# Will this change to a Trainium2 kernel pass its check?

The kernel runs 3 model parts in a row (cnx2, whispe, mpt1b) on the 8 cores of one Trainium2 chip. It is written with Tile and Bass and kept as a source tree under src/, which a build step joins into one file. The check builds it, runs it in the instruction-level simulator with the race detector on, and compares the outputs with a reference. The source before the change passes.

## The change

~~~diff
--- a/src/cnx2/conv.py
+++ b/src/cnx2/conv.py
@@ -14,7 +14,7 @@
             marks = {}
             for j in range(TAPS):
                 out, tap = t["diag"][:, k * TAPS + j, :], t["cols1"][:, COL_TAPS + j * 8 + k:COL_TAPS + j * 8 + k + 1]
-                if j < 4:
+                if j < 4 - k % 2:
                     marks[0] = dve.mark(nc.vector.tensor_scalar_mul(out, ident[:], tap))
                 elif j < 6:
                     marks[1] = act.mark(nc.scalar.activation(out, ident[:], ACT.Copy, scale=tap))
@@ -28,7 +28,7 @@
             ps = bank[:]
             for k in range(4):
                 at = (4 * half + k) * 128
-                m = nc.tensor.matmul(ps[:, k * WINDOW:(k + 1) * WINDOW], t["xw"][:, at:at + 128], t["move"][:, :], start=True, stop=True)
+                m = nc.tensor.matmul(ps[:, k * WINDOW:(k + 1) * WINDOW], t["xw"][:, at:at + 128], t["move"][:124, :], start=True, stop=True)
             m = pe.mark(m)
             lane, copy = ((act, nc.scalar.copy), (dve, nc.vector.tensor_copy))[half]
             lane.wait(m)
--- a/src/cnx2/plan.py
+++ b/src/cnx2/plan.py
@@ -9,7 +9,7 @@
     "xT0": ("s1", 0, [128, 4, 102], BF), "xT1": ("s1", 832, [128, 4, 102], BF), "z1": ("s1", 1664, [96, 1024], BF),
     "hs1a": ("s1", 3712, [128, 4, 96], BF), "hs1b": ("s1", 4480, [128, 4, 96], BF),
     "xr1": ("s1", 5248, [96, 1024], BF), "ls1": ("s1", 7296, [128, 1024], BF),
-    "rows1": ("s1", 9344, [72, 128], BF), "move": ("s1", 9600, [124, 102], BF), "move32": ("s1", 11040, [124, 102], F32),
+    "rows1": ("s1", 9344, [72, 128], BF), "move": ("s1", 9600, [128, 102], BF), "move32": ("s1", 11040, [128, 102], F32),
     "junk1": ("s1", 9856, [128, 384], BF),
     "st1": ("s1", 10624, [96, 2, 6], F32), "mv1": ("s1", 10688, [96, 2], F32), "rs1": ("s1", 10720, [96, 1], F32),
     "nm1": ("s1", 10752, [96, 1], F32), "sq1": ("s1", 10784, [128, 8], F32), "size1": ("s1", 10816, [128, 4], F32),
--- a/src/common/consts.py
+++ b/src/common/consts.py
@@ -16,8 +16,8 @@
     "brows": ("const", 4576, [128, 1024], BF), "power": ("const", 6624, [128, 2], F32),
 }
 def window_table():
-    r, i, j = np.arange(8)[:, None, None], np.arange(124)[None, :, None], np.arange(102)[None, None, :]
-    return (92 * r + i == 96 * r - 3 + j).astype(np.float32)
+    r, i, j = np.arange(8)[:, None, None], np.arange(128)[None, :, None], np.arange(102)[None, None, :]
+    return ((92 * r + i == 96 * r - 3 + j) & (i < 124)).astype(np.float32)
 def identities(nc, t):
     make_identity(nc, t["ident"][:])
     nc.vector.memset(t["ones"][:], 1.0)
--- a/src/common/warm.py
+++ b/src/common/warm.py
@@ -1,7 +1,7 @@
-def warm(g, n, bank, data):
+def warm(g, n, bank, data, by="ident"):
     t, L, nc = g.t, g.lanes, g.nc
     with L.section(f"warm{L.pe.n}") as done:
         for i in range(n):
-            m = nc.tensor.matmul(bank[:], t["ident"][:], data[:, 0, :512], start=True, stop=True)
-        done(L.pe.mark(m), t["ident"], data, bank)
+            m = nc.tensor.matmul(bank[:], t[by][:], data[:, :512] if len(data.shape) == 2 else data[:, 0, :512], start=True, stop=True)
+        done(L.pe.mark(m), t[by], data, bank)
 
--- a/src/schedule.py
+++ b/src/schedule.py
@@ -28,7 +28,9 @@
     nc, t, st = g.nc, g.t, g.stream
     st.issue("load.window", load1.window(g))
     st.issue("load.vectors1", load1.vectors(g), queue=nc.scalar)
+    act_table(g, ACT.Gelu_apprx_tanh)
     consts.identities(nc, t)
+    warm(g, 8, g.banks[5], t["brows"], by="ones")
     st.issue("load.up1", load1.up_weights(g))
     g.K, g.V = load3.cache(g, "K"), load3.cache(g, "V")
     g.wo2, g.mlp2, g.w3 = load2.out_weights(g), load2.mlp(g), load3.weights(g)
@@ -41,7 +43,7 @@
         flip(g, c, (b[3 + c % 2 * 2], b[4 + c % 2 * 2]))
     columns(g, "2", t["rows2"], config2.N_COLS, b[7], t["cols2"])
     warm(g, 4, b[7], t["wup1a"])
-    st.issue("load.down1", load1.down_weights(g) + g.K[3:5] + load1.residual(g) + load2.qkv_weights(g) + g.wo2[:1], after=[t["h1b"]])
+    st.issue("load.down1", load1.down_weights(g) + g.K[3:5] + load1.residual(g) + load2.qkv_weights(g), after=[t["h1b"]])
     consts.selections(g.nc, t)
     fold(g)
     up(g)
@@ -55,7 +57,7 @@
         down(g, c)
         send(g, c)
     down(g, 3)
-    st.issue("load.V1", g.V[1:2], after=[t["yr12"]])
+    st.issue("load.V1", g.V[1:2] + g.wo2[:1], after=[t["yr12"]])
     merge(g, False)
 def enter_whispe(g):
     t, b, st = g.t, g.banks, g.stream
@@ -71,12 +73,12 @@
     warm(g, 6, b[7], t["wdn1"])
     st.issue("load.o2", g.wo2[1:] + g.mlp2[:1] + load3.vectors(g), after=[t["h2b"]])
     qkv(g)
-    g.root.collect("y0", t["y0"], 4)
 def first_rows(g):
     t, b, st = g.t, g.banks, g.stream
     scores, biggest, soft, weigh, value, keep = (
         (lambda q, f=f: f(g, q)) for f in (attend.scores, attend.biggest, attend.soft, attend.weigh, attend.value, attend.keep))
     scores(0), biggest(0), soft(0), scores(1), scores(2), weigh(0), biggest(1), value(0), keep(0)
+    g.root.collect("y0", t["y0"], 4)
     st.issue("load.w3", g.mlp2[1:] + g.w3, after=[t["rmixA"]])
     soft(1), biggest(2), scores(3)
     for q in range(1, 7):
@@ -91,8 +93,8 @@
             keep(q - 2)
         if q == 4:
             oproj(g, True, b[0])
+    pair_norm(g, "_A", b[0][:], t["zA"], b[0], config2.EPS, keep=t["x2A"])
     act_table(g, ACT.Gelu_apprx_tanh)
-    pair_norm(g, "_A", b[0][:], t["zA"], b[0], config2.EPS, keep=t["x2A"])
     weigh(7), value(6), keep(5)
     to_channels(g, "whispe.chanA", t["zA"], (b[0], b[3]), (t["hAa"], t["hAb"]), (t["cols2"], config2.COL_GM), config2.COL_BM)
     value(7), keep(6), keep(7)
@@ -101,9 +103,9 @@
     columns(g, "3", t["rows3"], 16, b[3], t["cols3"])
     qkv3.slope_bias(g)
     clear_weights(g)
+    oproj(g, False, b[4])
     mlp_first.owned(g, b[0])
     st.issue("load.V", g.V[2:] + load3.out_weights(g), after=[t["rsA"]])
-    oproj(g, False, b[4])
     pair_norm(g, "_B", b[4][:], t["zB"], b[4], config2.EPS, keep=t["x2B"])
     to_channels(g, "whispe.chanB", t["zB"], b[5:7], (t["hsBa"], t["hsBb"]), (t["cols2"], config2.COL_GM), config2.COL_BM)
     for c in "ab":
@@ -112,29 +114,29 @@
 def next_token(g):
     t, b = g.t, g.banks
     pair_norm(g, "_3", t["y1A"][:], t["z3"], t["y1A"], config3.EPS)
-    act_table(g, ACT.Exp)
     qkv3.channels(g, b[1:3])
     qkv3.qkv(g, b[0], b[3])
-    scores(g, b[1], b[2])
-    mix(g, b[0], b[3], b[6])
-    g.root.collect("y0B", t["y0B"], 4)
-    act_table(g, ACT.Gelu_apprx_tanh)
     mlp.up(g, 0, b[4])
     mlp.up(g, 1, b[5])
-    out3.residual(g, b[1:3])
+    act_table(g, ACT.Exp)
+    scores(g, b[1], b[2])
+    act_table(g, ACT.Gelu_apprx_tanh)
+    mlp.up(g, 2, b[4])
+    mix(g, b[0], b[3], b[6])
+    mlp.up(g, 3, b[5])
+    mlp.down(g, 0, (b[2], b[4]))
+    mlp.down(g, 1, (b[5], b[7]))
+    out3.residual(g, (b[1], b[3]))
     out3.project(g, b[0])
-    mlp.up(g, 2, b[4])
-    mlp.up(g, 3, b[5])
+    mlp.down(g, 2, (b[2], b[4]))
+    mlp.down(g, 3, (b[5], b[7]))
+    out3.finish(g)
+    g.root.collect("y0B", t["y0B"], 4)
     g.root.store("y0", g.outs[0])
-    g.root.store("y0B", g.outs[0])
-    out3.finish(g)
-    mlp.down(g, 0, b[3:5])
-    mlp.down(g, 1, b[5:7])
-    mlp.down(g, 2, b[3:5])
-    mlp.down(g, 3, b[5:7])
     for c in range(2):
         mlp.total(g, c, b[c])
         g.root.store(f"y1{c}", g.outs[1])
+    g.root.store("y0B", g.outs[0])
 def act_table(g, func):
     with g.lanes.section(f"table.{func.name}"):
         g.lanes.act.mark(g.nc.scalar.preload_act_table(func))
--- a/src/whispe/attend.py
+++ b/src/whispe/attend.py
@@ -54,7 +54,7 @@
         dst = t["mixT"][:, 4 * (q % 2):4 * (q % 2) + 4, q // 2, :]
         done(L.dve.mark(nc.vector.tensor_scalar(dst, out[:, :64].rearrange("p (r i) -> p r i", i=16), bias, None, ALU.add)), t["mixT"], out, t["cols2"])
     if q == 0:
-        g.ex.gather(t["rmixA"][:], t["mixA"][:], "R p q -> S p R q")
+        g.ex.gather(t["rmixA"][:], t["mixA"][:], "R p q -> S p R q", alone=True)
     if q == 7:
         g.ex.scatter(t["rmix"][:], t["mixT"][:].rearrange("p s t i -> p (s t i)"), "R p (S c) -> S p R c")
 
~~~

## Review

The diff widens the tiles move and move32 in src/cnx2/plan.py from 124 to 128 partitions, while conv.py now slices move to 124 rows. Starting from that hunk: which tiles of the s1 region share byte columns with move at 9600 and move32 at 11040?

~~~text
$ cat -n src/cnx2/plan.py | sed -n '1,50p'
1	from src.cnx2.config import CHUNKS
2	from src.common.consts import BF, F32
3	PLAN = {
4	    "wup1a": ("wa", 0, [128, 4, 512], BF), "wup1b": ("wa", 4096, [128, 4, 512], BF), "wdn1": ("wa", 8192, [128, 4, 1024], BF),
5	    "xw": ("hd", 0, [124, 1024], BF), "hid1a": ("hd", 2048, [128, 4, 384], BF), "hid1b": ("hd", 5120, [128, 4, 384], BF),
6	    "diag": ("d", 0, [128, 56, 128], BF),
7	    **{f"{n}1{c}": (region, 2048 * tiles[0], [128, len(tiles), 1024], BF) for n, region in (("yp", "d"), ("yr", "yr")) for c, tiles in enumerate(CHUNKS)},
8	    "h1a": ("h1", 0, [128, 8, 4, 96], BF), "h1b": ("h1", 6144, [128, 8, 4, 96], BF),
9	    "xT0": ("s1", 0, [128, 4, 102], BF), "xT1": ("s1", 832, [128, 4, 102], BF), "z1": ("s1", 1664, [96, 1024], BF),
10	    "hs1a": ("s1", 3712, [128, 4, 96], BF), "hs1b": ("s1", 4480, [128, 4, 96], BF),
11	    "xr1": ("s1", 5248, [96, 1024], BF), "ls1": ("s1", 7296, [128, 1024], BF),
12	    "rows1": ("s1", 9344, [72, 128], BF), "move": ("s1", 9600, [124, 102], BF), "move32": ("s1", 11040, [124, 102], F32),
13	    "junk1": ("s1", 9856, [128, 384], BF),
14	    "st1": ("s1", 10624, [96, 2, 6], F32), "mv1": ("s1", 10688, [96, 2], F32), "rs1": ("s1", 10720, [96, 1], F32),
15	    "nm1": ("s1", 10752, [96, 1], F32), "sq1": ("s1", 10784, [128, 8], F32), "size1": ("s1", 10816, [128, 4], F32),
16	    "part1": ("s1", 10848, [128, 1], F32), "allp1": ("s1", 10880, [128, 8], F32), "tot1": ("s1", 10912, [128, 4], F32),
17	    "inv1": ("s1", 10944, [128, 1], F32), "sc1": ("s1", 10976, [128, 4], F32), "gs1": ("s1", 11008, [128, 4], F32),
18	    "y0": ("s2", 0, [128, 512], BF), "y0B": ("s2", 1024, [64, 512], BF),
19	}
20	ARRIVALS = ("h1a", "h1b", "allp1", "yr10", "yr11", "yr12", "yr13")
~~~

The lines show that move ends at 9600+102*2=9804, below junk1 at 9856, and move32 at 11040 lies above gs1 (11008+4*4=11024), so inside this plan neither shares bytes. Following move, move32, window_table and the s1 region from the diff: who fills the two tiles, with how many rows, and which other plans place tiles in s1?

~~~text
$ grep -rnE 'move32|"move"|window_table|"s1"|"xw"|alone|act_table|def region|REGIONS' src
src/mpt1b/plan.py:10:    "z3": ("s1", 0, [128, 512], BF),
src/mpt1b/plan.py:11:    "h3la": ("s1", 1024, [128, 4, 64], BF), "h3lb": ("s1", 1536, [128, 4, 64], BF), "h3ha": ("s1", 2048, [128, 4, 64], BF), "h3hb": ("s1", 2560, [128, 4, 64], BF),
src/mpt1b/plan.py:12:    "qT3": ("s1", 3072, [128, 128], BF), "prod3": ("s1", 3328, [128, 128], F32), "vT3": ("s1", 3840, [128, 128], F32),
src/mpt1b/plan.py:13:    "S3": ("s1", 4352, [128, 128], F32), "T3": ("s1", 4864, [128, 129], F32), "P3": ("s1", 5408, [128, 128], BF),
src/mpt1b/plan.py:14:    "D3": ("s1", 5920, [128, 128], BF), "mix3": ("s1", 6176, [128, 128], BF), "pT3": ("s1", 11584, [128, 2, 64, 2], BF),
src/mpt1b/plan.py:15:    "o3": ("s1", 6432, [128, 128], BF), "y1r": ("s1", 6944, [128, 1024], BF), "y2": ("s1", 8992, [128, 1024], BF),
src/mpt1b/plan.py:16:    "rows3": ("s1", 11264, [16, 128], BF), "mx3": ("s1", 11520, [128, 1], F32), "sm3": ("s1", 11552, [128, 1], F32),
src/main.py:32:            pid=nc.sync.partition_id(), moves=nc.inline_tensor(consts.window_table(), name="moves"),
src/cnx2/plan.py:5:    "xw": ("hd", 0, [124, 1024], BF), "hid1a": ("hd", 2048, [128, 4, 384], BF), "hid1b": ("hd", 5120, [128, 4, 384], BF),
src/cnx2/plan.py:9:    "xT0": ("s1", 0, [128, 4, 102], BF), "xT1": ("s1", 832, [128, 4, 102], BF), "z1": ("s1", 1664, [96, 1024], BF),
src/cnx2/plan.py:10:    "hs1a": ("s1", 3712, [128, 4, 96], BF), "hs1b": ("s1", 4480, [128, 4, 96], BF),
src/cnx2/plan.py:11:    "xr1": ("s1", 5248, [96, 1024], BF), "ls1": ("s1", 7296, [128, 1024], BF),
src/cnx2/plan.py:12:    "rows1": ("s1", 9344, [72, 128], BF), "move": ("s1", 9600, [124, 102], BF), "move32": ("s1", 11040, [124, 102], F32),
src/cnx2/plan.py:13:    "junk1": ("s1", 9856, [128, 384], BF),
src/cnx2/plan.py:14:    "st1": ("s1", 10624, [96, 2, 6], F32), "mv1": ("s1", 10688, [96, 2], F32), "rs1": ("s1", 10720, [96, 1], F32),
src/cnx2/plan.py:15:    "nm1": ("s1", 10752, [96, 1], F32), "sq1": ("s1", 10784, [128, 8], F32), "size1": ("s1", 10816, [128, 4], F32),
src/cnx2/plan.py:16:    "part1": ("s1", 10848, [128, 1], F32), "allp1": ("s1", 10880, [128, 8], F32), "tot1": ("s1", 10912, [128, 4], F32),
src/cnx2/plan.py:17:    "inv1": ("s1", 10944, [128, 1], F32), "sc1": ("s1", 10976, [128, 4], F32), "gs1": ("s1", 11008, [128, 4], F32),
src/cnx2/conv.py:25:        pe.wait(dve.mark(nc.vector.tensor_copy(t["move"][:, :], t["move32"][:, :])))
src/cnx2/conv.py:31:                m = nc.tensor.matmul(ps[:, k * WINDOW:(k + 1) * WINDOW], t["xw"][:, at:at + 128], t["move"][:, :], start=True, stop=True)
src/cnx2/conv.py:44:        done((pe, pe.n), ident, t["diag"], t["xw"], t["move"], t["rows1"], b[0], b[6], b[7])
src/cnx2/conv.py:46:        done((dve, dve.n), ident, t["cols1"], t["diag"], t["move"], t["move32"], t["xT1"], b[6], b[7])
src/cnx2/load.py:4:    return [(t["move32"], [(t["move32"][:, :], g.moves[bass.ds(pid, 1), :, :].rearrange("a i j -> (a i) j"))]),
src/cnx2/load.py:5:            (t["xw"], [(t["xw"][0:112, :], x[bass.ds(pid * 92, 112), :]), (t["xw"][112:124, :], x[bass.ds(pid * 92 + 112, 12), :])])]
src/schedule.py:53:    act_table(g, ACT.Exp)
src/schedule.py:65:        g.ex.gather(t["h2" + c][:], t["hs2" + c][:], "R p k c -> S p k R c", alone=(c == "b"))
src/schedule.py:94:    act_table(g, ACT.Gelu_apprx_tanh)
src/schedule.py:115:    act_table(g, ACT.Exp)
src/schedule.py:121:    act_table(g, ACT.Gelu_apprx_tanh)
src/schedule.py:138:def act_table(g, func):
src/schedule.py:140:        g.lanes.act.mark(g.nc.scalar.preload_act_table(func))
src/common/arena.py:3:REGIONS, _at = {}, 0
src/common/arena.py:14:    ("s1", 12544),
src/common/arena.py:17:    REGIONS[_name] = (_at, _bytes)
src/common/arena.py:30:        start, room = REGIONS[region]
src/common/consts.py:18:def window_table():
src/common/exchange.py:8:    def _send(self, dst, src, alone=False, **how):
src/common/exchange.py:11:        self.cc.wait_inc(sem, inc, acquire=[dst], block_collective=alone)
src/common/exchange.py:12:    def gather(self, dst, src, pattern, sizes=None, alone=False):
src/common/exchange.py:13:        self._send(dst, src, alone, repeat=pattern, sizes=sizes)
(41 lines in all)
~~~

The grep answers in part: src/cnx2/load.py:4 fills move32 whole from g.moves and src/mpt1b/plan.py:10-16 also lies in s1, where rows3 (11264 to 11520) shares bytes with move32 (11040 to 11448). Following src/common/arena.py from those hits: how does it place the tiles of region s1, and does it show how a later tile waits for an earlier one on its bytes?

~~~text
$ grep -rnE . src/common/arena.py
1:from concourse import mybir
2:SIZE = 212480
3:REGIONS, _at = {}, 0
4:for _name, _bytes in (
5:    ("const", 8192),
6:    ("wa", 16384),
7:    ("wb", 38912),
8:    ("ks", 32768),
9:    ("kt", 32768),
10:    ("d", 14336),
11:    ("h1", 12288),
12:    ("hd", 8192),
13:    ("yr", 12288),
14:    ("s1", 12544),
15:    ("s2", 23808),
16:):
17:    REGIONS[_name] = (_at, _bytes)
18:    _at += _bytes
19:assert _at <= SIZE, _at
20:class Arena:
21:    def __init__(self, nc, stack):
22:        self.nc = nc
23:        stack.enter_context(nc.sbuf_tensor("arena", [128, SIZE], mybir.dt.uint8))
24:        self.base = nc.sbuf_base - SIZE
25:        self.banks = [stack.enter_context(nc.psum_tensor(f"bank{i}", [128, 512], mybir.dt.float32)) for i in range(8)]
26:    def place(self, name, region, at, shape, dtype):
27:        size = mybir.dt.size(dtype)
28:        for n in shape[1:]:
29:            size *= n
30:        start, room = REGIONS[region]
31:        assert at % 32 == 0 and at + size <= room, (name, at, size, room)
32:        return self.nc.alloc_sbuf_tensor_at(name, shape, dtype, offset=self.base + start + at)
33:    def place_all(self, plan):
34:        return {n: self.place(n, *where) for n, where in plan.items()}
~~~

The diff reorders src/schedule.py heavily. Which order of loads, sections and collects stands in the first 80 lines of the source before the change?

~~~text
$ cat -n src/schedule.py | sed -n '1,80p'
1	from src.cnx2 import load as load1
2	from src.cnx2.conv import conv
3	from src.cnx2.down import down, send
4	from src.cnx2.fold import fold
5	from src.cnx2.grn import scale, sizes
6	from src.cnx2.merge import merge
7	from src.cnx2.norm import norm
8	from src.cnx2.up import up
9	from src.common import consts
10	from src.common.consts import ACT
11	from src.common.norm import pair_norm
12	from src.common.transpose import columns, to_channels
13	from src.common.warm import warm
14	from src.mpt1b import config as config3, load as load3, out as out3, qkv as qkv3
15	from src.mpt1b.cache import flip
16	from src.mpt1b.mix import clear_weights, mix
17	from src.mpt1b.scores import scores
18	from src.whispe import attend, config as config2, load as load2, mlp, mlp_first
19	from src.whispe.oproj import oproj
20	from src.whispe.qkv import qkv
21	def run(g):
22	    begin(g)
23	    layer_1(g)
24	    enter_whispe(g)
25	    first_rows(g)
26	    next_token(g)
27	def begin(g):
28	    nc, t, st = g.nc, g.t, g.stream
29	    st.issue("load.window", load1.window(g))
30	    st.issue("load.vectors1", load1.vectors(g), queue=nc.scalar)
31	    consts.identities(nc, t)
32	    st.issue("load.up1", load1.up_weights(g))
33	    g.K, g.V = load3.cache(g, "K"), load3.cache(g, "V")
34	    g.wo2, g.mlp2, g.w3 = load2.out_weights(g), load2.mlp(g), load3.weights(g)
35	    st.issue("load.K0", g.K[:3] + load2.vectors(g) + load2.bias_rows(g))
36	def layer_1(g):
37	    t, b, st = g.t, g.banks, g.stream
38	    conv(g)
39	    norm(g)
40	    for c in range(3):
41	        flip(g, c, (b[3 + c % 2 * 2], b[4 + c % 2 * 2]))
42	    columns(g, "2", t["rows2"], config2.N_COLS, b[7], t["cols2"])
43	    warm(g, 4, b[7], t["wup1a"])
44	    st.issue("load.down1", load1.down_weights(g) + g.K[3:5] + load1.residual(g) + load2.qkv_weights(g) + g.wo2[:1], after=[t["h1b"]])
45	    consts.selections(g.nc, t)
46	    fold(g)
47	    up(g)
48	    sizes(g)
49	    flip(g, 3, (b[3], b[4]))
50	    flip(g, 4, (b[5], b[6]))
51	    st.issue("load.K5", g.K[5:] + g.V[:1], after=[t["allp1"]])
52	    scale(g)
53	    act_table(g, ACT.Exp)
54	    for c in range(3):
55	        down(g, c)
56	        send(g, c)
57	    down(g, 3)
58	    st.issue("load.V1", g.V[1:2], after=[t["yr12"]])
59	    merge(g, False)
60	def enter_whispe(g):
61	    t, b, st = g.t, g.banks, g.stream
62	    pair_norm(g, "_2", b[6][:], t["z2"], b[6], config2.EPS, keep=t["y0"])
63	    to_channels(g, "whispe.enter", t["z2"], b[3:5], (t["hs2a"], t["hs2b"]), (t["cols2"], config2.COL_GA), config2.COL_BA)
64	    for c in "ab":
65	        g.ex.gather(t["h2" + c][:], t["hs2" + c][:], "R p k c -> S p k R c", alone=(c == "b"))
66	    for h in range(2):
67	        g.ex.gather(t["yA"][:, h, :], t["y0"][64 * h:64 * h + 16, :], "R i c -> S (R i) c")
68	    send(g, 3)
69	    for c in range(5, 8):
70	        flip(g, c, (b[3 + c % 2 * 2], b[4 + c % 2 * 2]))
71	    warm(g, 6, b[7], t["wdn1"])
72	    st.issue("load.o2", g.wo2[1:] + g.mlp2[:1] + load3.vectors(g), after=[t["h2b"]])
73	    qkv(g)
74	    g.root.collect("y0", t["y0"], 4)
75	def first_rows(g):
76	    t, b, st = g.t, g.banks, g.stream
77	    scores, biggest, soft, weigh, value, keep = (
78	        (lambda q, f=f: f(g, q)) for f in (attend.scores, attend.biggest, attend.soft, attend.weigh, attend.value, attend.keep))
79	    scores(0), biggest(0), soft(0), scores(1), scores(2), weigh(0), biggest(1), value(0), keep(0)
80	    st.issue("load.w3", g.mlp2[1:] + g.w3, after=[t["rmixA"]])
~~~

arena.py:26-34 places the tiles of region s1 at fixed offsets; how a later tile there waits for an earlier one these lines do not show. alone is block_collective (exchange.py:11). The diff also puts warm on brows and ones right after identities, before load.K0 with bias_rows (schedule.py:35). Following consts.py: what writes ones, ident and brows there?

~~~text
$ cat -n src/common/consts.py | sed -n '1,60p'
1	import numpy as np
2	from concourse import mybir
3	from concourse.masks import make_identity
4	BF = mybir.dt.bfloat16
5	F32 = mybir.dt.float32
6	ALU = mybir.AluOpType
7	ACT = mybir.ActivationFunctionType
8	AX = mybir.AxisListType
9	PLAN = {
10	    "ident": ("const", 0, [128, 128], BF), "ident32": ("const", 256, [128, 128], F32), "ones": ("const", 768, [128, 128], BF),
11	    "mean4096": ("const", 1024, [128, 128], F32), "pick": ("const", 1536, [128, 4, 64], BF),
12	    "sel": ("const", 2560, [128, 6, 64], BF), "eps": ("const", 3328, [128, 2], F32),     "selrow": ("const", 3392, [128, 2, 128], BF), "ones32": ("const", 3904, [128, 1], F32), "row32": ("const", 6656, [1, 128], F32),
13	    "halves": ("const", 7200, [128, 2, 16], BF), "mod16": ("const", 7296, [128, 16], F32), "eps8": ("const", 7360, [1, 8], F32),
14	    "cols1": ("const", 3936, [128, 72], F32), "cols2": ("const", 4224, [128, 48], F32), "cols3": ("const", 4416, [128, 16], F32),
15	    "bias3": ("const", 4480, [128, 2], F32), "dist3": ("const", 4512, [128, 1], F32), "slope3": ("const", 4544, [128, 2], BF),
16	    "brows": ("const", 4576, [128, 1024], BF), "power": ("const", 6624, [128, 2], F32),
17	}
18	def window_table():
19	    r, i, j = np.arange(8)[:, None, None], np.arange(124)[None, :, None], np.arange(102)[None, None, :]
20	    return (92 * r + i == 96 * r - 3 + j).astype(np.float32)
21	def identities(nc, t):
22	    make_identity(nc, t["ident"][:])
23	    nc.vector.memset(t["ones"][:], 1.0)
24	    nc.vector.memset(t["power"][:, 0:1], -0.5)
25	    nc.vector.memset(t["power"][:, 1:2], 0.5)
26	    nc.vector.memset(t["brows"][:], 0.0)
27	def selections(nc, t):
28	    v, ident, sel, selrow = nc.vector, t["ident"], t["sel"], t["selrow"]
29	    v.memset(t["mean4096"][:], 1.0 / 4096)
30	    v.memset(t["row32"][:], 1.0)
31	    v.memset(t["eps8"][:], 0.0)
32	    v.memset(t["eps8"][:, 0:1], 1e-6)
33	    v.memset(t["pick"][:], 0.0)
34	    for r in range(4):
35	        v.memset(t["pick"][32 * r:32 * r + 1, r, :], 1.0)
36	    v.memset(t["halves"][:], 0.0)
37	    for h in range(2):
38	        v.memset(t["halves"][64:65, h, 8 * h:8 * h + 8], 1.0)
39	    v.memset(sel[:], 0.0)
40	    v.reduce_sum(t["mod16"][:], ident[:].rearrange("p (g i) -> p i g", i=16), axis=AX.X)
41	    for g in range(6):
42	        v.tensor_copy(sel[:, g, 16 * (g % 4):16 * (g % 4) + 16], t["mod16"][:])
43	    v.memset(t["ones32"][:], 1.0)
44	    v.tensor_copy(t["ident32"][:], ident[:])
45	    v.memset(selrow[:], 0.0)
46	    for h in range(2):
47	        for q in range(2):
48	            v.tensor_copy(selrow[64 * h:64 * h + 64, h, 64 * q:64 * q + 64], ident[64 * h:64 * h + 64, 64 * h:64 * h + 64])
~~~

The diff gives warm the tile brows as data while bias_rows sits in a later load on schedule.py:35. Following brows, bank 5 and the lane and stream helpers: where is brows written and read in src, and where are section, issue, collect and store defined?

~~~text
$ grep -rnE 'brows|"ones"|def (section|issue|collect|store|mark|wait|wait_inc|acquire|release|bias_rows|done)\b|class ' src
src/mpt1b/mix.py:23:        dve.wait(pe.mark(nc.tensor.matmul(b_d[:, :128], t["ones"][:], t["D3"][:], start=True, stop=True)))
src/mpt1b/mix.py:30:        done(m, *caches, pT, t["ones"], t["D3"], t["ident"], b_p, b_d, b_m)
src/cnx2/merge.py:11:            nc.tensor.matmul(out, t["pick"][:, 0, :rows], t["brows"][:, cols], start=False, stop=False)
src/cnx2/merge.py:17:        done(m, bank, t["ident"], t["xr1"], t["pick"], t["brows"], t["sel"], *(t[f"yr1{c}"] for c in chunks))
src/cnx2/fold.py:6:        k = L.dve.mark(nc.vector.tensor_mul(t["brows"][0:1, :], t["brows"][0:1, :], t["ls1"][0:1, :]))
src/cnx2/fold.py:7:        done(k, t["wdn1"], t["brows"], t["ls1"])
src/common/arena.py:20:class Arena:
src/common/stream.py:1:class Stream:
src/common/stream.py:10:    def issue(self, name, loads, after=(), queue=None):
src/common/order.py:2:class Lane:
src/common/order.py:5:    def mark(self, inst):
src/common/order.py:9:    def wait(self, *marks):
src/common/order.py:16:class Lanes:
src/common/order.py:24:    def section(self, name):
src/common/order.py:26:        def done(mark, *tensors):
src/common/root.py:9:class Root:
src/common/root.py:15:    def collect(self, name, src, engines):
src/common/root.py:30:    def store(self, name, out):
src/common/consts.py:10:    "ident": ("const", 0, [128, 128], BF), "ident32": ("const", 256, [128, 128], F32), "ones": ("const", 768, [128, 128], BF),
src/common/consts.py:16:    "brows": ("const", 4576, [128, 1024], BF), "power": ("const", 6624, [128, 2], F32),
src/common/consts.py:23:    nc.vector.memset(t["ones"][:], 1.0)
src/common/consts.py:26:    nc.vector.memset(t["brows"][:], 0.0)
src/common/exchange.py:2:class Exchange:
src/whispe/mlp.py:38:            nc.tensor.matmul(bank[at, :], t["pick"][:, ROW_DOWN, :32], t["brows"][:, cols], start=True, stop=False)
src/whispe/mlp.py:43:        done(m, t["pick"], t["brows"], t["sel"], arrived, bank)
src/whispe/mlp_first.py:9:            nc.tensor.matmul(out, t["brows"][:, cols], t["pick"][:, ROW_UP, :], start=True, stop=False)
src/whispe/mlp_first.py:22:        done((pe, pe.n), t["brows"], t["pick"], t["wup2"], t["hAa"], t["hAb"], t["hidA"], t["wdn2"], b_up, *downs)
src/whispe/mlp_first.py:30:            nc.tensor.matmul(bank[:16, :], t["halves"][:, h, :], t["brows"][:, 512 * h:512 * h + 512], start=(h == 0), stop=False)
src/whispe/mlp_first.py:34:        done(m, t["halves"], t["brows"], t["sel"], t["rypAa"], t["rypAb"], bank)
src/whispe/load.py:8:def bias_rows(g):
src/whispe/load.py:9:    b, row = g.t["brows"], lambda n: g.ins[n][:].rearrange("(a c) -> a c", a=1)
src/whispe/oproj.py:9:            nc.tensor.matmul(out, t["pick"][:, ROW_O, :], t["brows"][:, cols], start=True, stop=False)
src/whispe/oproj.py:19:        done(m, mix, res, t["wo2a"], t["wo2b"], t["ident"], t["pick"], t["brows"], bank)
src/build.py:43:class Module:
src/build.py:112:            self.edit(n.lineno, line.index(n.name.encode(), line.index(b"class " if isinstance(n, ast.ClassDef) else b"def ", n.col_offset) + 4), n.name, self.prefix + n.name)
~~~

The answer on brows: consts.py:26 zeroes it in identities, before the added warm, so those bytes are written; bias_rows (whispe/load.py:8) writes it after. Open hazards: the load over brows while warm reads it, wo2 moved behind yr12, the delayed collects of y0 and y0B, reordered bank and table use, and alone. From the grep hit: how do Lane, Lanes and section in order.py order them?

~~~text
$ cat -n src/common/order.py | sed -n '1,60p'
1	from contextlib import contextmanager
2	class Lane:
3	    def __init__(self, tc, engine, name):
4	        self.engine, self.sem, self.n, self.base = engine, tc.alloc_semaphore(name), 0, 0
5	    def mark(self, inst):
6	        inst.then_inc(self.sem, 1)
7	        self.n += 1
8	        return self, self.n
9	    def wait(self, *marks):
10	        need = {}
11	        for lane, n in marks:
12	            need[lane] = max(n, need.get(lane, 0))
13	        for lane, n in need.items():
14	            if n > lane.base:
15	                self.engine.wait_ge(lane.sem, n - lane.base)
16	class Lanes:
17	    def __init__(self, tc):
18	        nc = tc.nc
19	        self.tc = tc
20	        self.pe, self.act, self.dve, self.pool = (
21	            Lane(tc, e, n) for e, n in ((nc.tensor, "pe"), (nc.scalar, "act"), (nc.vector, "dve"), (nc.gpsimd, "pool")))
22	        self.all = (self.pe, self.act, self.dve, self.pool)
23	    @contextmanager
24	    def section(self, name):
25	        table = {}
26	        def done(mark, *tensors):
27	            lane, n = mark
28	            table.setdefault((lane.sem, n - lane.base), []).extend(t[:] for t in tensors)
29	        with self.tc.tile_critical(name=name, done=table):
30	            yield done
31	            for lane in self.all:
32	                if lane.n > lane.base:
33	                    table.setdefault((lane.sem, lane.n - lane.base), [])
34	        for lane in self.all:
35	            lane.base = lane.n
~~~

The lines show that each section is one tile_critical whose done table lists tiles under lane marks, with lane counts rebased per section. Following the moved load wo2[:1] and the delayed collects in the diff: in root.py from the earlier hit, which engines, semaphores and tiles do collect and store use, and in what order?

~~~text
$ cat -n src/common/root.py | sed -n '1,60p'
1	from concourse import mybir
2	from concourse.replica_groups import get_cc_xor_peer_info
3	from src.common.consts import BF
4	PARTS = {"y0": (0, 4, (0, 64)), "y0B": (512, 2, (0, 32)), "y10": (0, 2, (0, 64)), "y11": (256, 2, (32, 96))}
5	def few(mask, n):
6	    bits = [1 << b for b in range(16) if mask >> b & 1][:n]
7	    assert len(bits) == n, (mask, n)
8	    return sum(bits)
9	class Root:
10	    def __init__(self, g):
11	        self.g = g
12	        self.bufs = {n: g.nc.dram_tensor(f"root_{n}", [128 * tiles, 1024], BF) for n, (_, tiles, _) in PARTS.items()}
13	    def arrivals(self):
14	        return [b[:, :] for b in self.bufs.values()]
15	    def collect(self, name, src, engines):
16	        cc, sem, (_, tiles, starts) = self.g.ex.cc, self.g.ex.slot(), PARTS[name]
17	        places = self.bufs[name][:, :].rearrange("(t r i) (h c) -> r h t i c", r=8, i=16, h=2)
18	        for arm in self.g.tc.SwitchCoreId([mybir.EngineType.Pool, mybir.EngineType.SP], n=128):
19	            rank = arm.logical % 8
20	            if rank == 0:
21	                for h in range(2):
22	                    for k in range(tiles):
23	                        at = starts[h] + 16 * k
24	                        self.g.nc.sync.dma_start(out=places[0, h, k], in_=src[at:at + 16, :])
25	                cc.wait_inc(sem, 14 * engines, acquire=[self.bufs[name][:, :]])
26	            else:
27	                to = get_cc_xor_peer_info(arm.logical, rank, node_id_4=arm.node_id_4)
28	                for h in range(2):
29	                    cc.remote_dma(places[rank, h], src[starts[h]:starts[h] + 16 * tiles, :], remote_sem=sem, pid=to.peer_pid, routing_id=to.peer_routing_id, dma_engine_mask=few(to.peer_dma_mask, engines))
30	    def store(self, name, out):
31	        first, tiles, _ = PARTS[name]
32	        for arm in self.g.tc.SwitchCoreId([mybir.EngineType.SP], n=128):
33	            if arm.logical % 8 == 0:
34	                self.g.nc.sync.dma_start(out=out[first:first + 128 * tiles, :], in_=self.bufs[name][:, :])
~~~

The lines show that collect takes a slot from ex.slot(), writes peers' rows into rank 0's DRAM buffer and there declares 14*engines increments by a wait_inc that acquires the buffer, while store copies that buffer out on SP. Since the diff moves collects past other transfers and adds alone: in exchange.py, how are slots handed out or reused, and what does a remote write wait for at the receiver?

~~~text
$ cat -n src/common/exchange.py | sed -n '1,50p'
1	GROUPS = [list(range(8))]
2	class Exchange:
3	    def __init__(self, cc):
4	        self.cc, self.next = cc, 0
5	    def slot(self):
6	        self.next += 1
7	        return self.cc.sems[self.next - 1]
8	    def _send(self, dst, src, alone=False, **how):
9	        sem = self.slot()
10	        inc = self.cc.remote_dma_broadcast_einops(dst, src, remote_sem=sem, **how)
11	        self.cc.wait_inc(sem, inc, acquire=[dst], block_collective=alone)
12	    def gather(self, dst, src, pattern, sizes=None, alone=False):
13	        self._send(dst, src, alone, repeat=pattern, sizes=sizes)
14	    def scatter(self, dst, src, pattern, sizes=None):
15	        self._send(dst, src, rearrange=pattern, sizes=sizes)
~~~

The lines show a fresh semaphore per slot (exchange.py:5-7), so moved collects share no count; what the receiver must finish first they do not show. Delayed collects read y0 (s2 0 to 1024) and y0B (s2 1024 to 2048, cnx2/plan.py:18) later, and wo2[:1] lands later. Which tiles of the other plans share bytes in s2 and in the weight and cache regions?

~~~text
$ grep -rnE '\("(s2|hd|wa|wb|d|yr|h1|ks|kt)", ?[0-9a-z]|ARRIVALS|\(region, |BF\) for |F32\) for ' src
src/mpt1b/plan.py:4:    **{f"K{c}": ("ks", 4096 * c, [128, PER, 2, 128], BF) for c in range(CHUNKS)},
src/mpt1b/plan.py:5:    **{f"V{c}": ("ks", 4096 * c, [128, PER, 2, 128], BF) for c in range(CHUNKS)},
src/mpt1b/plan.py:6:    **{f"KT{c}": ("kt", 4096 * c, [128, PER, 2, 2, 64], BF) for c in range(CHUNKS)},
src/mpt1b/plan.py:7:    "wq3": ("wa", 0, [128, 16, 256], BF), "wk3": ("wa", 8192, [128, 16, 256], BF), "wv3": ("d", 0, [128, 16, 256], BF),
src/mpt1b/plan.py:8:    "wo3": ("yr", 0, [128, 16, 2, 128], BF),
src/mpt1b/plan.py:9:    "rmix3": ("h1", 8192, [128, 8, 128], BF), "ry2": ("hd", 0, [128, 8, 128], BF),
src/mpt1b/plan.py:18:ARRIVALS = ("rmix3", "ry2")
src/main.py:36:        arrivals = [t[n][:] for n in plan1.ARRIVALS + plan2.ARRIVALS + plan3.ARRIVALS] + g.root.arrivals()
src/cnx2/plan.py:4:    "wup1a": ("wa", 0, [128, 4, 512], BF), "wup1b": ("wa", 4096, [128, 4, 512], BF), "wdn1": ("wa", 8192, [128, 4, 1024], BF),
src/cnx2/plan.py:5:    "xw": ("hd", 0, [124, 1024], BF), "hid1a": ("hd", 2048, [128, 4, 384], BF), "hid1b": ("hd", 5120, [128, 4, 384], BF),
src/cnx2/plan.py:6:    "diag": ("d", 0, [128, 56, 128], BF),
src/cnx2/plan.py:7:    **{f"{n}1{c}": (region, 2048 * tiles[0], [128, len(tiles), 1024], BF) for n, region in (("yp", "d"), ("yr", "yr")) for c, tiles in enumerate(CHUNKS)},
src/cnx2/plan.py:8:    "h1a": ("h1", 0, [128, 8, 4, 96], BF), "h1b": ("h1", 6144, [128, 8, 4, 96], BF),
src/cnx2/plan.py:18:    "y0": ("s2", 0, [128, 512], BF), "y0B": ("s2", 1024, [64, 512], BF),
src/cnx2/plan.py:20:ARRIVALS = ("h1a", "h1b", "allp1", "yr10", "yr11", "yr12", "yr13")
src/common/norm.py:5:        plan["st" + n], plan["mv" + n], plan["rs" + n] = (region, at, [128, 2, 6]), (region, at + 64, [128, 2]), (region, at + 96, [128, 1])
src/common/arena.py:6:    ("wa", 16384),
src/common/arena.py:7:    ("wb", 38912),
src/common/arena.py:8:    ("ks", 32768),
src/common/arena.py:9:    ("kt", 32768),
src/common/arena.py:10:    ("d", 14336),
src/common/arena.py:11:    ("h1", 12288),
src/common/arena.py:12:    ("hd", 8192),
src/common/arena.py:13:    ("yr", 12288),
src/common/arena.py:15:    ("s2", 23808),
src/common/root.py:12:        self.bufs = {n: g.nc.dram_tensor(f"root_{n}", [128 * tiles, 1024], BF) for n, (_, tiles, _) in PARTS.items()}
src/whispe/plan.py:4:    "wqkv2": ("wb", 0, [128, 3, 8, 128], BF), "wo2a": ("wb", 6144, [128, 4, 1024], BF), "wo2b": ("wb", 14336, [128, 4, 1024], BF),
src/whispe/plan.py:5:    "wup2": ("wb", 22528, [128, 8, 512], BF), "wdn2": ("wb", 30720, [128, 4, 1024], BF),
src/whispe/plan.py:6:    "yp2a": ("wb", 6144, [128, 2, 1024], BF), "yp2b": ("wb", 10240, [128, 2, 1024], BF),
src/whispe/plan.py:7:    "yr2a": ("wb", 14336, [128, 2, 1024], BF), "yr2b": ("wb", 18432, [128, 2, 1024], BF),
src/whispe/plan.py:8:    "h2a": ("h1", 0, [128, 4, 8, 64], BF), "h2b": ("h1", 4096, [128, 4, 8, 64], BF),
src/whispe/plan.py:9:    "hma": ("h1", 0, [128, 8, 4, 64], BF), "hmb": ("h1", 4096, [128, 8, 4, 64], BF),
src/whispe/plan.py:10:    "yA": ("h1", 8192, [128, 2, 512], BF), "rmixA": ("h1", 10240, [128, 8, 64], BF), "rmix": ("h1", 11264, [128, 8, 64], BF),
src/whispe/plan.py:11:    "rypAa": ("hd", 4096, [128, 256], BF), "rypAb": ("hd", 4608, [128, 256], BF), "rsA": ("hd", 5120, [128, 512], BF),
src/whispe/plan.py:12:    "hid2": ("d", 8192, [128, 4, 512], BF),
src/whispe/plan.py:14:    "z2": ("s2", 2048, [128, 512], BF), "zA": ("s2", 3072, [128, 512], BF), "zB": ("s2", 2048, [128, 512], BF),
src/whispe/plan.py:15:    "hs2a": ("s2", 4096, [128, 4, 64], BF), "hs2b": ("s2", 4608, [128, 4, 64], BF),
src/whispe/plan.py:16:    "qT": ("s2", 5120, [128, 512], BF), "kT": ("s2", 6144, [128, 512], BF), "v2": ("s2", 7168, [128, 4, 128], BF),
src/whispe/plan.py:17:    "P0": ("s2", 8192, [128, 512], BF), "P1": ("s2", 9216, [128, 512], BF),
src/whispe/plan.py:18:    "PT0": ("s2", 10240, [128, 4, 128], BF), "PT1": ("s2", 11264, [128, 4, 128], BF),
(48 lines in all)
~~~

The shown lines put yr2a and yr2b (wb 14336 to 22528) on wo2b, yp2 on wo2a, rmix3 on yA and ry2 on early hd; none shown except y0 and y0B covers s2 0 to 2048, though the list was cut. Since mlp.down(0) and mlp.down(1) now run before project: which lines write, send and read yp2, yr2, hid2, y1r, ry2 and y0B, and where does merge run?

~~~text
$ grep -rnE '"y0B|hid2|"yp2|"yr2|y1r|"ry2|"y2"|"x2B|in after|critical|merge\(|x2\{|x2"' src
src/mpt1b/plan.py:9:    "rmix3": ("h1", 8192, [128, 8, 128], BF), "ry2": ("hd", 0, [128, 8, 128], BF),
src/mpt1b/plan.py:15:    "o3": ("s1", 6432, [128, 128], BF), "y1r": ("s1", 6944, [128, 1024], BF), "y2": ("s1", 8992, [128, 1024], BF),
src/mpt1b/plan.py:18:ARRIVALS = ("rmix3", "ry2")
src/mpt1b/out.py:9:            done(act.mark(nc.scalar.copy(t["y1r"][:, 512 * h:512 * h + 512], banks[h][:])), t["y1r"], banks[h])
src/mpt1b/out.py:22:    g.ex.gather(t["ry2"][:], t["o3"][:], "R p c -> S p R c")
src/mpt1b/out.py:29:            done(lane.mark(add(t["y2"][:, cols], t["ry2"][:, 4 * h:4 * h + 4, :].rearrange("p r c -> p (r c)"), t["y1r"][:, cols], ALU.add)), t["y2"], t["ry2"], t["y1r"])
src/mpt1b/out.py:31:        nc.sync.dma_start(out=g.outs[2][:, 1024 * q:1024 * q + 1024], in_=t["y2"][64 * q:64 * q + 64, :])
src/cnx2/merge.py:2:def merge(g, rest):
src/cnx2/merge.py:20:            done(act.mark(nc.scalar.copy(t["y0B"][:], bank[:64, :])), bank, t["y0B"])
src/cnx2/plan.py:18:    "y0": ("s2", 0, [128, 512], BF), "y0B": ("s2", 1024, [64, 512], BF),
src/schedule.py:59:    merge(g, False)
src/schedule.py:100:    merge(g, True)
src/schedule.py:107:    pair_norm(g, "_B", b[4][:], t["zB"], b[4], config2.EPS, keep=t["x2B"])
src/schedule.py:120:    g.root.collect("y0B", t["y0B"], 4)
src/schedule.py:129:    g.root.store("y0B", g.outs[0])
src/common/stream.py:13:        with self.tc.tile_critical(name=name, done=table):
src/common/stream.py:15:                queue.keepalive_nop([queue.lower_ap(t[:]) for t in after])
src/common/stream.py:17:                table[(self.gate, 1)] = [t[:] for t in after]
src/common/order.py:29:        with self.tc.tile_critical(name=name, done=table):
src/common/root.py:4:PARTS = {"y0": (0, 4, (0, 64)), "y0B": (512, 2, (0, 32)), "y10": (0, 2, (0, 64)), "y11": (256, 2, (32, 96))}
src/whispe/mlp.py:12:        out, src = t["hid2"][:, m, :].rearrange("p (m r i) -> p r m i", r=8, i=16), bank[:].rearrange("p (r m i) -> p r m i", r=8, i=16)
src/whispe/mlp.py:13:        done(act.mark(nc.scalar.activation(out, src, ACT.Gelu_apprx_tanh, bias=t["cols2"][:, COL_UP + m:COL_UP + m + 1])), t["hid2"], t["cols2"], bank)
src/whispe/mlp.py:18:    yp = t["yp2" + c]
src/whispe/mlp.py:22:                mm = nc.tensor.matmul(bank[:], t["hid2"][:, m, tile * 128:(tile + 1) * 128], t["wdn2"][:, m, h * 512:(h + 1) * 512], start=(m == 0), stop=(m == 3))
src/whispe/mlp.py:28:        done(mm, t["hid2"], t["wdn2"])
src/whispe/mlp.py:30:        g.ex.scatter(t["yr2" + c][:], yp[:], "R (S i) t c -> S (R i) t c", sizes={"i": 16})
src/whispe/mlp.py:34:    rows, arrived = slice(32 * c, 32 * c + 32), t["yr2" + "ab"[c]]
src/whispe/mlp.py:46:            m = dve.mark(nc.vector.tensor_tensor(t[f"y1{c}"][at, :], bank[at, :], t["x2B"][at, :], ALU.add))
src/whispe/mlp.py:47:        done(m, t[f"y1{c}"], t["x2B"], bank)
src/whispe/plan.py:6:    "yp2a": ("wb", 6144, [128, 2, 1024], BF), "yp2b": ("wb", 10240, [128, 2, 1024], BF),
src/whispe/plan.py:7:    "yr2a": ("wb", 14336, [128, 2, 1024], BF), "yr2b": ("wb", 18432, [128, 2, 1024], BF),
src/whispe/plan.py:12:    "hid2": ("d", 8192, [128, 4, 512], BF),
src/whispe/plan.py:22:    "x2B": ("s2", 19072, [128, 512], F32), "hsBa": ("s2", 21120, [128, 4, 64], BF), "hsBb": ("s2", 21632, [128, 4, 64], BF),
src/whispe/plan.py:27:ARRIVALS = ("h2a", "h2b", "hma", "hmb", "yA", "rmixA", "rmix", "rypAa", "rypAb", "rsA", "yr2a", "yr2b")
~~~

The lines put merge(g, True) at schedule.py:100, ahead of the moved collect, with y0B written at merge.py:20; mlp.py:22 reads every m of hid2, so down needs all four ups, which the new order gives. Sends of yr2 and ry2 are at mlp.py:30 and out.py:22. Which remaining tiles of whispe/plan.py could overwrite y0 or y0B before their delayed collects?

~~~text
$ cat -n src/whispe/plan.py | sed -n '1,30p'
1	from src.common.consts import BF, F32
2	from src.common.norm import stats_plan
3	PLAN = {
4	    "wqkv2": ("wb", 0, [128, 3, 8, 128], BF), "wo2a": ("wb", 6144, [128, 4, 1024], BF), "wo2b": ("wb", 14336, [128, 4, 1024], BF),
5	    "wup2": ("wb", 22528, [128, 8, 512], BF), "wdn2": ("wb", 30720, [128, 4, 1024], BF),
6	    "yp2a": ("wb", 6144, [128, 2, 1024], BF), "yp2b": ("wb", 10240, [128, 2, 1024], BF),
7	    "yr2a": ("wb", 14336, [128, 2, 1024], BF), "yr2b": ("wb", 18432, [128, 2, 1024], BF),
8	    "h2a": ("h1", 0, [128, 4, 8, 64], BF), "h2b": ("h1", 4096, [128, 4, 8, 64], BF),
9	    "hma": ("h1", 0, [128, 8, 4, 64], BF), "hmb": ("h1", 4096, [128, 8, 4, 64], BF),
10	    "yA": ("h1", 8192, [128, 2, 512], BF), "rmixA": ("h1", 10240, [128, 8, 64], BF), "rmix": ("h1", 11264, [128, 8, 64], BF),
11	    "rypAa": ("hd", 4096, [128, 256], BF), "rypAb": ("hd", 4608, [128, 256], BF), "rsA": ("hd", 5120, [128, 512], BF),
12	    "hid2": ("d", 8192, [128, 4, 512], BF),
13	    "rows2": ("s1", 12288, [48, 128], BF),
14	    "z2": ("s2", 2048, [128, 512], BF), "zA": ("s2", 3072, [128, 512], BF), "zB": ("s2", 2048, [128, 512], BF),
15	    "hs2a": ("s2", 4096, [128, 4, 64], BF), "hs2b": ("s2", 4608, [128, 4, 64], BF),
16	    "qT": ("s2", 5120, [128, 512], BF), "kT": ("s2", 6144, [128, 512], BF), "v2": ("s2", 7168, [128, 4, 128], BF),
17	    "P0": ("s2", 8192, [128, 512], BF), "P1": ("s2", 9216, [128, 512], BF),
18	    "PT0": ("s2", 10240, [128, 4, 128], BF), "PT1": ("s2", 11264, [128, 4, 128], BF),
19	    "mixA": ("s2", 12288, [128, 64], BF), "mixT": ("s2", 12416, [128, 8, 4, 16], BF), "x2A": ("s2", 13440, [128, 512], F32),
20	    "hAa": ("s2", 15488, [128, 4, 64], BF), "hAb": ("s2", 16000, [128, 4, 64], BF), "hidA": ("s2", 16512, [128, 4, 64], BF),
21	    "ypAa": ("s2", 17024, [128, 256], BF), "ypAb": ("s2", 17536, [128, 256], BF), "sA": ("s2", 17024, [16, 512], BF), "y1A": ("s2", 18048, [128, 512], BF),
22	    "x2B": ("s2", 19072, [128, 512], F32), "hsBa": ("s2", 21120, [128, 4, 64], BF), "hsBb": ("s2", 21632, [128, 4, 64], BF),
23	    "y10": ("s2", 22144, [128, 512], BF), "y11": ("s2", 2048, [128, 512], BF),
24	    **{n: (*where, F32) for n, where in stats_plan(("_2", "_A", "_3", "_B"), "s2", 23168).items()},
25	    **{n: ("s2", 23680 + 32 * i, [128, 1], F32) for i, n in enumerate(("mx0", "mx1", "sm0", "sm1"))},
26	}
27	ARRIVALS = ("h2a", "h2b", "hma", "hmb", "yA", "rmixA", "rmix", "rypAa", "rypAb", "rsA", "yr2a", "yr2b")
~~~

The lines show no tile of whispe/plan.py in s2 below 2048, so nothing listed there overwrites y0 or y0B; y11 lies at 2048. Left open are block_collective inside the library, stream.py's load ordering and the Gelu and Exp table switches, none of which was read in full. The question for the check: does the changed kernel run clean with matching outputs?

## Verdict

1. The change widens move and move32 to 128 rows, warms bank 5 from ones and brows, moves wo2[:1], y0, y0B and several sections, and sets alone on rmixA.
2. move ends at 9600+102*2=9804, below junk1 at 9856; move32 spans 11040 to 11040+102*4=11448, past gs1's end at 11024. rows3 at 11264 already shared those columns. load.py:4 fills all rows, the added rows of the table are zero, and the matmul takes 124.
3. brows was used only later; consts.py:23 and 26 now precede the warm, so it reads ones and zeros. The later DMA into brows likely waits through Tile; stream.py was not read in full.
4. y0 and y0B occupy s2 0 to 2048; cnx2, mpt1b and whispe plans show no other tile there. merge(g, True) at schedule.py:100 precedes the y0B collect. Slots are fresh (exchange.py:5-7), so counts cannot mix.
5. The heaviest risk is mlp.down(0) and mlp.down(1) running before project: yr2 arrives on wo2b. down reads from every slice m of hid2, and all four ups precede it; hm arrivals likely follow every core's oproj(False). The banks of residual (1, 3), project (0) and down (2, 4, 5, 7) are disjoint.
6. wo2[:1] at wb 6144 still precedes oproj and yp2a.
7. Open: alone's effect in the library and the table switches. The new order of calls is the same for every core, so a block likely ends.

Forecast: passes.

## The check

~~~text
tile_stack_cnx2_whispe_mpt1b.py: 37 modules, 1164 lines
Relative error of output 0 in the simulator: 2.859e-03
Relative error of output 1 in the simulator: 4.534e-03
Relative error of output 2 in the simulator: 5.890e-03
1 passed
~~~

## What the pass rests on

The check answered the question: the kernel passed, with relative errors 2.859e-03, 4.534e-03 and 5.890e-03. The effect of alone on the rmixA gather stayed open in the review, since attend.py sets block_collective through exchange.py:11. In the library, where is block_collective defined and described?

~~~text
$ grep -rnE block_collective lib/concourse
(library or docs, not printed)
~~~

The hit list answers that tile.py defines it at lines 734 to 806 and that open_sends.py:656 names it in a message about an executed wait. Which later instructions does a wait hold with and without block_collective?

~~~text
$ cat -n lib/concourse/tile.py | sed -n '730,806p'
(library or docs, not printed)
~~~

The message at open_sends.py:656 came up in the same hit list as the definition in tile.py. What condition raises it, and does it concern sends that are still open when Pool has executed no wait?

~~~text
$ cat -n lib/concourse/open_sends.py | sed -n '610,670p'
(library or docs, not printed)
~~~

The lines answer that alone turns the marker into a Pool wait ahead of this same collective's later sends, signals and waits, and that open_sends.py concerns ring resets; neither shows the change resting on it. mlp.py:12 and 22 from the earlier grep tie down to every slice of hid2. Does mlp.down itself wait for the ups, or does the order in schedule.py decide?

~~~text
$ cat -n src/whispe/mlp.py | sed -n '1,48p'
1	from src.common.consts import ACT, ALU
2	from src.whispe.config import COL_UP, ROW_DOWN, tile_of
3	def up(g, m, bank):
4	    t, L, nc = g.t, g.lanes, g.nc
5	    pe, act, dve, pool = L.all
6	    with L.section(f"whispe.up{m}") as done:
7	        for kk in range(8):
8	            mm = nc.tensor.matmul(bank[:], t["wup2"][:, tile_of(kk), 128 * m:128 * m + 128], t["hm" + "ab"[kk // 4]][:, :, kk % 4, :], start=(kk == 0), stop=(kk == 7))
9	        mm = pe.mark(mm)
10	        done(mm, t["wup2"], t["hma"], t["hmb"], bank)
11	        act.wait(mm)
12	        out, src = t["hid2"][:, m, :].rearrange("p (m r i) -> p r m i", r=8, i=16), bank[:].rearrange("p (r m i) -> p r m i", r=8, i=16)
13	        done(act.mark(nc.scalar.activation(out, src, ACT.Gelu_apprx_tanh, bias=t["cols2"][:, COL_UP + m:COL_UP + m + 1])), t["hid2"], t["cols2"], bank)
14	def down(g, tile, banks):
15	    t, L, nc = g.t, g.lanes, g.nc
16	    pe, act, dve, pool = L.all
17	    c, n = "ab"[tile // 2], tile % 2
18	    yp = t["yp2" + c]
19	    with L.section(f"whispe.down{tile}") as done:
20	        for h, bank in enumerate(banks):
21	            for m in range(4):
22	                mm = nc.tensor.matmul(bank[:], t["hid2"][:, m, tile * 128:(tile + 1) * 128], t["wdn2"][:, m, h * 512:(h + 1) * 512], start=(m == 0), stop=(m == 3))
23	            lane, copy = ((dve, nc.vector.tensor_copy), (act, nc.scalar.copy))[h]
24	            mm = pe.mark(mm)
25	            done(mm, bank)
26	            lane.wait(mm)
27	            done(lane.mark(copy(yp[:, n, h * 512:(h + 1) * 512], bank[:])), bank, yp)
28	        done(mm, t["hid2"], t["wdn2"])
29	    if n:
30	        g.ex.scatter(t["yr2" + c][:], yp[:], "R (S i) t c -> S (R i) t c", sizes={"i": 16})
31	def total(g, c, bank):
32	    t, L, nc = g.t, g.lanes, g.nc
33	    pe, act, dve, pool = L.all
34	    rows, arrived = slice(32 * c, 32 * c + 32), t["yr2" + "ab"[c]]
35	    with L.section(f"whispe.total{c}") as done:
36	        parts = [(slice(64 * h + 32 * c, 64 * h + 32 * c + 32), slice(512 * h, 512 * h + 512)) for h in range(2)]
37	        for at, cols in parts:
38	            nc.tensor.matmul(bank[at, :], t["pick"][:, ROW_DOWN, :32], t["brows"][:, cols], start=True, stop=False)
39	        for k in range(2):
40	            for at, cols in parts:
41	                m = nc.tensor.matmul(bank[at, :], t["sel"][:, 2 * c + k, rows], arrived[:, k, cols], start=False, stop=(k == 1))
42	        m = pe.mark(m)
43	        done(m, t["pick"], t["brows"], t["sel"], arrived, bank)
44	        dve.wait(m)
45	        for at, _ in parts:
46	            m = dve.mark(nc.vector.tensor_tensor(t[f"y1{c}"][at, :], bank[at, :], t["x2B"][at, :], ALU.add))
47	        done(m, t[f"y1{c}"], t["x2B"], bank)
48	    g.root.collect(f"y1{c}", t[f"y1{c}"], 8)
~~~

The lines answer the question: mlp.py:14-28 waits on no count of the ups and reads all four slices of hid2 by matmul, so the order of calls in schedule.py and Tile's dependence on the earlier write decide it. Does the kernel fail when the call for slice 3 comes one place later, behind the first down?

The change moves mlp.down(0) and mlp.down(1) ahead of project, and the order of mlp.up(3) before mlp.down(0) is what gives Tile a write of hid2 slice 3 to wait for. down has no wait of its own for that slice. Without the order, the matmul of mlp.down(0) at mlp.py:22 with m = 3 reads the first 128 columns of that slice, bytes 11264 to 11520 of region d (8192+3*512*2=11264), which no write through hid2 has filled and which lie in the range of diag (128*56*2=14336 bytes).

~~~diff
--- a/src/schedule.py
+++ b/src/schedule.py
@@ -123,8 +123,8 @@
     act_table(g, ACT.Gelu_apprx_tanh)
     mlp.up(g, 2, b[4])
     mix(g, b[0], b[3], b[6])
+    mlp.down(g, 0, (b[2], b[4]))
     mlp.up(g, 3, b[5])
-    mlp.down(g, 0, (b[2], b[4]))
     mlp.down(g, 1, (b[5], b[7]))
     out3.residual(g, (b[1], b[3]))
     out3.project(g, b[0])
~~~

A bad read: the check should report that the matmul of mlp.down(0) at mlp.py:22 reads hid2 slice 3 from bytes unwritten through hid2 or last written through another tensor, likely diag or yp1.

~~~text
tile_stack_cnx2_whispe_mpt1b.py: 37 modules, 1164 lines
E   concourse.bass_interp.WorkerFailure: Worker process crashed during simulation: 1 (exit code 1), 2 (exit code 1), 3 (exit code 1), 4 (exit code 1), 5 (exit code 1), 6 (exit code 1), 7 (exit code 1), 8 (exit code 1)
E   Worker 1 raised RuntimeError: Attempt to read data for sbuf tensor timed_kernel/hid2_176 (id: 89) accessed memory that's potentially conflicting with
E     - timed_kernel/yp13_125 (debug: Some(OpDebugInfo(OpDebugInfoData { op_name: None, tensorizer_id: None, filename: Some("tile_stack_cnx2_whispe_mpt1b.py"), lineno: Some(35), bass_funcname: Some("common_arena__Arena.place"), kernel_name: Some("test_tile_stack_cnx2_whispe_mpt1b:timed_kernel"), 
E    [len(self.mem_ids) = 183]
E   caused by RuntimeError: in instruction I-2805: OpDebugInfo(OpDebugInfoData { op_name: None, tensorizer_id: None, filename: Some("tile_stack_cnx2_whispe_mpt1b.py"), lineno: Some(846), bass_funcname: Some("whispe_mlp__down"), kernel_name: Some("test_tile_stack_cnx2_whispe_mpt1b:timed_kernel"), 
E   (The other workers' errors are in this exception's `raised`, and on stderr.)
1 failed
~~~

## Why

In src/schedule.py the changed next_token calls mlp.up for slices 0 to 3 of hid2 before mlp.down(0), as the source before the change does. In each down the matmuls at src/whispe/mlp.py:22 read 128 columns of all four slices, and down itself waits on no mark of the ups. The changed kernel passed. With only mlp.down(0) moved one place ahead of mlp.up(3), the run failed: in whispe_mlp__down on worker 1 a read of hid2 met memory potentially conflicting with yp13, which src/cnx2/plan.py:7 places in region d, where hid2 also lies. That isolates this one order; the other hunks, such as the wider move tile, the moved wo2 load or alone on rmixA, are not isolated. In these runs the kernel held with all four ups ahead of the first down and failed with the last up behind it.

Read before the verdict: src/cnx2/plan.py:1-50, src/schedule.py:1-80, src/common/consts.py:1-60, src/common/order.py:1-60, src/common/root.py:1-60, src/common/exchange.py:1-50, src/whispe/plan.py:1-30.
